# Will this change to a Trainium2 kernel pass its check?

The kernel runs 3 model parts in a row (ast, sdxl, stablelm) on the 8 cores of one Trainium2 chip. It is written with Tile and Bass and kept as a source tree under src/, which a build step joins into one file. The check builds it, runs it in the instruction-level simulator with the race detector on, and compares the outputs with a reference. The source before the change passes.

## The change

~~~diff
--- a/src/ast/attention.py
+++ b/src/ast/attention.py
@@ -9,5 +9,5 @@
     norm.to_features(env, x, D, stats, EPS, cols["g_a"], cols["b_a"], hT, busy=8 if i else 4)
     return selfattention.run(
         env, hT, x, KT, weights, REGIONS[i], mem.tile("x_mid", [TOK, D], F32), rows["b_o"],
-        bias_k=cols["b_k"], bias_q=cols["b_q"], bias_v=lambda: late["b_v"], between=lambda: keep_warm(env, BUSY[i]))
+        bias_k=cols["b_k"], bias_q=cols["b_q"], bias_v=lambda: late["b_v"], busy=BUSY[i], at_end=lambda: keep_warm(env, 4, ring="spare"))
 
--- a/src/common/arena.py
+++ b/src/common/arena.py
@@ -3,6 +3,7 @@
 RINGS = {
     "one": (0, 1, 2, 3, 4, 5, 6, 7),
     "scores": (0, 2), "turned": (4, 5), "mixed": (6, 7),
+    "spare": (0, 1, 2, 3),
     "cross": (0, 2), "cross_turned": (4, 5), "cross_mixed": (6, 7),
     "lm_product": (0, 1, 2, 3, 4, 5), "lm_turn": (6, 7),
     "lm_scores": (0, 1), "lm_turned": (2, 3), "lm_mixed": (4, 5), "lm_out": (6, 7),
--- a/src/common/attend.py
+++ b/src/common/attend.py
@@ -4,7 +4,7 @@
 TILES = CORES * TOK // P
 GROUP = 8
 FLIPPED = TILES * TOK // 2
-def self_attend(env, heads, all_, mix, second_half):
+def self_attend(env, heads, all_, mix, second_half, at_end):
     nc, mem = env.nc, env.mem
     s, top, p, turned, pT, acc, sums = {}, {}, {}, {}, {}, {}, {}
     def scores(h):
@@ -47,7 +47,7 @@
         nc.vector.tensor_tensor(out, acc[g][:TOK, :n], inv[:, :n].unsqueeze(2).to_broadcast([TOK, n, HEAD]), op=ALU.mult)
     pipeline([
         (scores, 0), (flip, 2), (lambda h: empty(h, 1), 2), (top_of, 0), (weigh, 0), (lambda h: h == 1 and second_half(), 0),
-        (lambda h: empty(h, 0), 2), (mix_in, 3)], heads)
+        (lambda h: empty(h, 0), 2), (mix_in, 3), (lambda h: h == heads - 1 and at_end(), 0)], heads)
 def turn(env, x, out, bias=None):
     nc, mem = env.nc, env.mem
     kt, t = out.shape[1], x.shape[0]
--- a/src/common/selfattention.py
+++ b/src/common/selfattention.py
@@ -1,14 +1,15 @@
 from src.common import attend, qkv, residual
 from src.common.env import BF16, P, TOK
-def run(env, hT, x, kt, weights, regions, out, row, between, bias_k=None, bias_q=None, bias_v=None, later=None):
+from src.common.warm import keep_warm
+def run(env, hT, x, kt, weights, regions, out, row, busy, at_end, bias_k=None, bias_q=None, bias_v=None, later=None):
     mem, d = env.mem, kt * P
     all_ = qkv.keys_values(env, weights["k"], weights["v"], hT, kt, regions, bias_k)
     qkv.queries(env, weights["q"], hT, kt, 0, bias_q)
     if later:
         weights["o"] = later()
-    between()
+    keep_warm(env, busy)
     mix = mem.tile("mix", [TOK, d], BF16)
-    attend.self_attend(env, 2 * kt, all_, mix, lambda: qkv.queries(env, weights["q"], hT, kt, 1, bias_q))
+    attend.self_attend(env, 2 * kt, all_, mix, lambda: qkv.queries(env, weights["q"], hT, kt, 1, bias_q), at_end)
     mixT = mem.tile("mixT", [P, kt, TOK], BF16)
     attend.turn(env, mix, mixT, bias=bias_v and bias_v())
     return residual.add_product(env, x, row, weights["o"], mixT, kt, d, out)
--- a/src/common/stream.py
+++ b/src/common/stream.py
@@ -13,7 +13,7 @@
     def __init__(self, env, base, end, in_flight=3):
         self.env, self.base, self.end, self.head = env, base, end, base
         self.sems = [env.tc.alloc_semaphore("stream%d" % i) for i in range(in_flight)]
-        self.count, self.gates, self.between = 0, [], []
+        self.count, self.gates, self.between = 0, [], {}
     def place(self, size):
         size = -(-size // ALIGN) * ALIGN
         if self.head + size > self.end:
@@ -41,8 +41,8 @@
                     after(env, env.tc.active_crit_inst, marker)
                 env.nc.sync.dma_start(out=view, in_=src).then_inc(sem, 16)
             self.gates = []
-            if self.between:
-                self.between.pop(0).issue(env.nc.sync)
+            if self.count in self.between:
+                self.between.pop(self.count).issue(env.nc.sync)
             pieces.append(((k0, k1, n0, n1), slot[:].rearrange("p (k n) -> p k n", k=k1 - k0)))
         return Weight(pieces)
     def load_again(self, dram, full, kt, n):
--- a/src/common/warm.py
+++ b/src/common/warm.py
@@ -1,6 +1,6 @@
 from src.common.env import F32, P
-def keep_warm(env, n):
-    ps = env.mem.bank([P, 512], F32)
+def keep_warm(env, n, ring="one"):
+    ps = env.mem.bank([P, 512], F32, ring=ring)
     for _ in range(n):
         env.nc.tensor.matmul(ps[:], lhsT=env.ident[:], rhs=env.fuel[:], start=True, stop=True)
 
--- a/src/schedule.py
+++ b/src/schedule.py
@@ -24,10 +24,9 @@
     vectors = ast_layer.Vectors(env, first, rest)
     sdxl, lm = sdxl_layer.Layer(env, others), stablelm_layer.Layer(env, others)
     asts = [ast_layer.Layer(env, i, vectors) for i in range(2)]
-    env.stream.between = [first, rest]
+    env.stream.between = {1: first, 6: rest, 8: others}
     lm.folded.clear()
     x, stats = asts[0].attention(x, stats)
-    others.issue(env.nc.sync)
     mem.scope = "ast0"
     x, stats = asts[0].ffn(x, stats, mem.tile("x_end", [TOK, AST_D], F32))
     x, stats = asts[1].attention(x, stats)
--- a/src/sdxl/memory.py
+++ b/src/sdxl/memory.py
@@ -17,7 +17,7 @@
         self.make_values()
     def turn(self):
         for k0 in range(0, MEM_KT, 8):
-            ps = self.env.mem.bank([P, 8, P], BF16)
+            ps = self.env.mem.bank([P, 8, P], BF16, ring="spare")
             for k in range(8):
                 self.env.nc.tensor.transpose(ps[:, k, :], self.src[:, k0 + k :: MEM_KT], self.env.ident[:])
             self.env.copy(self.memT[:, k0 : k0 + 8, :], ps[:], "act" if k0 else "dve")
@@ -26,7 +26,7 @@
         self.env.net.gather(out, own, "R p f -> S p R f")
         return out
     def make_keys(self):
-        ps = self.env.mem.bank([P, MEM_PAIRS, P], F32)
+        ps = self.env.mem.bank([P, MEM_PAIRS, P], F32, ring="spare")
         for m in range(MEM_PAIRS):
             for k in range(MEM_KT):
                 self.env.nc.tensor.matmul(ps[:, m, :], lhsT=self.w_k.at(k, m * P, (m + 1) * P), rhs=self.memT[:, k, :], start=k == 0, stop=k == MEM_KT - 1)
@@ -34,7 +34,7 @@
         self.env.nc.scalar.copy(own[:], ps[:])
         self.keys = self.share(own[:].rearrange("p m t -> p (m t)"), 0).rearrange("p r (m t) -> p r m t", t=P)
     def make_values(self):
-        ps = self.env.mem.bank([P, WIDE], F32)
+        ps = self.env.mem.bank([P, WIDE], F32, ring="spare")
         for k in range(MEM_KT):
             self.env.nc.tensor.matmul(ps[:], lhsT=self.memT[:, k, :], rhs=self.w_v.at(k, 0, WIDE), start=k == 0, stop=k == MEM_KT - 1)
         own = self.env.mem.tile("own_cv", [P, WIDE], BF16)
--- a/src/sdxl/plan.py
+++ b/src/sdxl/plan.py
@@ -2,11 +2,11 @@
 from src.sdxl.config import D, KT, MEM_D, MEM_PAIRS, MINE
 STAGES = ["sdxl." + s for s in ("norm", "qkv", "attend", "out", "cq", "cross", "co", "gate_up", "down")]
 def buffers():
-    first_use = "sdxl.qkv"
+    first_use = "sdxl.attend"
     table = (
         ("cols", 4 * 70, 1, "setup", "sdxl.gate_up"), ("direct", 2 * 60, 1, "setup", "sdxl.norm"), ("packed", 2 * P, 1, "setup", "sdxl.norm"),
         ("b_o", 2 * D, 1, "setup", "sdxl.out"), ("b_co", 2 * D, 1, "setup", "sdxl.co"), ("b_down", 2 * D, 1, "setup", "sdxl.down"),
-        ("mem_in", 2 * MEM_D, 1, "ast1.up", "sdxl.qkv"), ("memT", 2 * MEM_D, 1, first_use, "sdxl.qkv"),
+        ("mem_in", 2 * MEM_D, 1, "sdxl.norm", "sdxl.out"), ("memT", 2 * MEM_D, 1, first_use, "sdxl.out"),
         ("own_ck", 2 * MEM_PAIRS * P, 1, first_use, "sdxl.cross"), ("own_cv", 2 * MEM_PAIRS * P, 1, first_use, "sdxl.cross"),
         ("x_self", 4 * D, 1, "sdxl.out", "sdxl.co"), ("x_cross", 4 * D, 1, "sdxl.co", "sdxl.down"),
         ("z", 2 * D, 1, "sdxl.norm", "sdxl.gate_up"), ("hT", 2 * KT * TOK, 1, "sdxl.norm", "sdxl.gate_up"),
--- a/src/sdxl/self_attention.py
+++ b/src/sdxl/self_attention.py
@@ -5,10 +5,12 @@
     return {n: env.stream.load(env.ins["sdxl_w_" + n], SQUARE_CUTS) for n in names}
 def run(env, x, stats, source, cols, row):
     mem, weights = env.mem, load(env, "kvq")
-    source.load()
     hT = mem.tile("hT", [P, KT, TOK], BF16)
     norm.to_features(env, x, D, stats, EPS, cols["g_a"], cols["b_a"], hT)
+    def later():
+        w_o = load(env, "o")["o"]
+        source.load()
+        return w_o
     return selfattention.run(
-        env, hT, x, KT, weights, ("r0", "r1"), mem.tile("x_self", [TOK, D], F32), row, between=source.make,
-        later=lambda: load(env, "o")["o"])
+        env, hT, x, KT, weights, ("r0", "r1"), mem.tile("x_self", [TOK, D], F32), row, busy=14, at_end=source.make, later=later)
 
--- a/src/stablelm/layer.py
+++ b/src/stablelm/layer.py
@@ -19,11 +19,11 @@
         self.folded.load()
         self.w_o = self.env.stream.load(self.env.ins["stablelm_w_o"], CUTS, run=PAIRS)
     def aside(self, n):
-        if n == 4:
+        if n == 3:
             self.scoped(self.load)
             self.scoped(self.folded.weights)
-        if n >= 5:
-            for u in range(6 * (n - 5), 6 * (n - 4)):
+        if n >= 4:
+            for u in range(5 * (n - 4), 5 * (n - 3)):
                 self.scoped(lambda: self.folded.fold(u))
     def run(self, x, stats, send_y1):
         env, t, self.env.mem.scope = self.env, self.tables, "lm"
~~~

## Review

In what order does src/schedule.py issue the layers, the vectors and the aside work?

~~~text
$ cat -n src/schedule.py | sed -n '1,43p'
1	from src.ast import layer as ast_layer
2	from src.ast.config import D as AST_D
3	from src.common import acttables, consts, plan
4	from src.common.arena import Arena
5	from src.common.env import BF16, F32, SBUF_BYTES, TOK, Env
6	from src.common.exchange import Net
7	from src.common.small import Small
8	from src.common.stream import Stream
9	from src.sdxl import layer as sdxl_layer
10	from src.sdxl.config import D as SDXL_D
11	from src.stablelm import layer as stablelm_layer
12	from src.stablelm.config import D as LM_D
13	def run(stack, tc, ins, outs):
14	    env = Env(tc, ins, outs)
15	    mem = env.mem = Arena(stack, tc, plan.buffers(), plan.stages())
16	    env.stream = Stream(env, mem.end, SBUF_BYTES)
17	    print("weight ring:", SBUF_BYTES - mem.end, "bytes")
18	    env.net = Net(env, stack, plan.REGIONS, plan.RESULTS, plan.EXCHANGES)
19	    stack.enter_context(tc.manual_schedule())
20	    acttables.use(env, acttables.EXP)
21	    first, rest, others = Small(env, "small0"), Small(env, "small1"), Small(env, "small2")
22	    consts.build(env)
23	    x, stats = ast_layer.enter(env)
24	    vectors = ast_layer.Vectors(env, first, rest)
25	    sdxl, lm = sdxl_layer.Layer(env, others), stablelm_layer.Layer(env, others)
26	    asts = [ast_layer.Layer(env, i, vectors) for i in range(2)]
27	    env.stream.between = [first, rest]
28	    lm.folded.clear()
29	    x, stats = asts[0].attention(x, stats)
30	    others.issue(env.nc.sync)
31	    mem.scope = "ast0"
32	    x, stats = asts[0].ffn(x, stats, mem.tile("x_end", [TOK, AST_D], F32))
33	    x, stats = asts[1].attention(x, stats)
34	    lm.scoped(lm.tables.prepare)
35	    mem.scope = "ast"
36	    y0 = mem.tile("y0", [TOK, SDXL_D], BF16)
37	    _, stats = asts[1].ffn(x, stats, y0)
38	    mem.scope = "lm"
39	    y1 = mem.tile("x2", [TOK, LM_D], BF16)
40	    stats = sdxl.run(
41	        y0, stats, y1, at_queries=lambda: lm.scoped(lm.tables.build),
42	        at_gates=lambda: env.net.result("y0", y0[:, :AST_D], outs[0])(), aside=lm.aside)
43	    lm.run(y1, stats, lambda: env.net.result("y1", y1[:, :SDXL_D], outs[1]))
~~~

Line 27 sets the stream's between list to first and rest, line 30 issues others after the first attention, and line 19 sets a manual schedule. How does src/common/stream.py count loads, gate slots and pop the between entries?

~~~text
$ cat -n src/common/stream.py | sed -n '1,59p'
1	from src.common.env import BF16, P
2	from src.common.order import after
3	ALIGN = 64
4	class Weight:
5	    def __init__(self, pieces):
6	        self.pieces = pieces
7	    def at(self, k, c0, c1, step=1):
8	        for (k0, k1, n0, n1), view in self.pieces:
9	            if k0 <= k < k1 and n0 <= c0 and c1 <= n1:
10	                return view[:, k - k0, c0 - n0 : c1 - n0 : step]
11	        raise KeyError((k, c0, c1))
12	class Stream:
13	    def __init__(self, env, base, end, in_flight=3):
14	        self.env, self.base, self.end, self.head = env, base, end, base
15	        self.sems = [env.tc.alloc_semaphore("stream%d" % i) for i in range(in_flight)]
16	        self.count, self.gates, self.between = 0, [], []
17	    def place(self, size):
18	        size = -(-size // ALIGN) * ALIGN
19	        if self.head + size > self.end:
20	            self.head = self.base
21	        at, self.head = self.head, self.head + size
22	        return at
23	    def load(self, dram, cuts, run=None):
24	        env, kt = self.env, dram.shape[0] // P
25	        run = run or kt
26	        tiled = dram.rearrange("(r p i) n -> p r i n", p=P, i=run)
27	        pieces = []
28	        for k0, k1, n0, n1 in cuts:
29	            n = (k1 - k0) * (n1 - n0)
30	            slot = env.mem.pool.tile([P, n], BF16, name="w", offset=self.place(2 * n))
31	            view = slot[:].rearrange("p (k n) -> p k n", k=k1 - k0)
32	            if run == kt:
33	                    src = tiled[:, 0, k0:k1, n0:n1]
34	            else:
35	                view = slot[:].rearrange("p (r i n) -> p r i n", i=run, n=n1 - n0)
36	                src = tiled[:, k0 // run : k1 // run, :, n0:n1]
37	            sem = self.sems[self.count % len(self.sems)]
38	            self.count += 1
39	            with env.tc.tile_critical(name="stream", done={(sem, 16): [slot[:]]}):
40	                for marker in self.gates:
41	                    after(env, env.tc.active_crit_inst, marker)
42	                env.nc.sync.dma_start(out=view, in_=src).then_inc(sem, 16)
43	            self.gates = []
44	            if self.between:
45	                self.between.pop(0).issue(env.nc.sync)
46	            pieces.append(((k0, k1, n0, n1), slot[:].rearrange("p (k n) -> p k n", k=k1 - k0)))
47	        return Weight(pieces)
48	    def load_again(self, dram, full, kt, n):
49	        env, rest = self.env, dram.shape[0] - full * kt
50	        slot = env.mem.pool.tile([P, kt, n], BF16, name="w", offset=self.place(2 * kt * n))
51	        env.nc.gpsimd.memset(slot[64:], 0.0)
52	        sem = self.sems[self.count % len(self.sems)]
53	        self.count += 1
54	        with env.tc.tile_critical(name="stream", done={(sem, 32): [slot[:]]}):
55	            env.nc.sync.dma_start(out=slot[:full], in_=dram[: full * kt, :].rearrange("(p k) n -> p k n", k=kt)).then_inc(sem, 16)
56	            env.nc.sync.dma_start(out=slot[full : full + 1, :rest, :], in_=dram[full * kt :, :].unsqueeze(0)).then_inc(sem, 16)
57	        return Weight([((0, kt, 0, n), slot[:])])
58	    def hold_for(self, marker):
59	        self.gates.append(marker)
~~~

How does src/common/arena.py place tiles, banks and scopes, and how do the rings map to banks?

~~~text
$ cat -n src/common/arena.py | sed -n '1,50p'
1	ALIGN = 64
2	BANK = 2048
3	RINGS = {
4	    "one": (0, 1, 2, 3, 4, 5, 6, 7),
5	    "scores": (0, 2), "turned": (4, 5), "mixed": (6, 7),
6	    "cross": (0, 2), "cross_turned": (4, 5), "cross_mixed": (6, 7),
7	    "lm_product": (0, 1, 2, 3, 4, 5), "lm_turn": (6, 7),
8	    "lm_scores": (0, 1), "lm_turned": (2, 3), "lm_mixed": (4, 5), "lm_out": (6, 7),
9	}
10	def place(buffers, stages):
11	    at = {name: i for i, name in enumerate(stages)}
12	    placed, offsets = [], {}
13	    order = sorted(buffers, key=lambda key: -buffers[key][0])
14	    for key in order:
15	        size, copies, first, last = buffers[key]
16	        size = -(-size // ALIGN) * ALIGN
17	        born, dies = at[first], at[last]
18	        assert born <= dies, key
19	        offsets[key] = []
20	        for _ in range(copies):
21	            taken = sorted((o, o + n) for o, n, b, d in placed if b <= dies and born <= d)
22	            spot = 0
23	            for lo, hi in taken:
24	                if spot + size <= lo:
25	                    break
26	                spot = max(spot, hi)
27	            placed.append((spot, size, born, dies))
28	            offsets[key].append(spot)
29	    return offsets, max(o + n for o, n, _, _ in placed)
30	class Arena:
31	    def __init__(self, stack, tc, buffers, stages):
32	        self.offsets, self.end = place(buffers, stages)
33	        self.limits = {key: entry[0] for key, entry in buffers.items()}
34	        self.turn, self.ring_turn = dict.fromkeys(self.offsets, 0), dict.fromkeys(RINGS, 0)
35	        self.scope = ""
36	        self.pool = stack.enter_context(tc.sbuf_pool(name="arena", bufs=1))
37	        self.psum = stack.enter_context(tc.psum_pool(name="banks", bufs=1))
38	    def tile(self, name, shape, dtype):
39	        key = (self.scope, name) if (self.scope, name) in self.offsets else ("", name)
40	        size = 4 if "32" in str(dtype) else 2
41	        for n in shape[1:]:
42	            size *= n
43	        assert size <= self.limits[key], (key, size, self.limits[key])
44	        spots = self.offsets[key]
45	        self.turn[key] += 1
46	        return self.pool.tile(shape, dtype, name=name, offset=spots[(self.turn[key] - 1) % len(spots)])
47	    def bank(self, shape, dtype, ring="one"):
48	        places = RINGS[ring]
49	        self.ring_turn[ring] += 1
50	        return self.psum.tile(shape, dtype, name=ring, offset=BANK * places[(self.ring_turn[ring] - 1) % len(places)])
~~~

Stream line 38 counts pieces across cuts and line 45 issues one entry after each of the first pieces; arena lines 10 to 29 place buffers by stage lifetimes, while line 50 places banks by ring. When does src/sdxl/memory.py allocate mem_in, memT and its banks?

~~~text
$ cat -n src/sdxl/memory.py | sed -n '1,47p'
1	from src.common.env import BF16, CORES, F32, HEAD, P
2	from src.sdxl.config import MEM_D, MEM_KT, MEM_PAIRS
3	import concourse.bass as bass
4	WIDE = MEM_PAIRS * P
5	class Memory:
6	    def __init__(self, env):
7	        self.env = env
8	    def load(self):
9	        env, first = self.env, (self.env.nc.sync.partition_id() % 5) * WIDE
10	        self.src = env.mem.tile("mem_in", [P, MEM_D], BF16)
11	        env.nc.sync.dma_start(out=self.src[:], in_=env.ins["sdxl_mem"][:, :])
12	        self.w_k, self.w_v = (env.stream.load(env.ins["sdxl_w_c" + n][:, bass.ds(first, WIDE)], [(0, MEM_KT, 0, WIDE)]) for n in "kv")
13	    def make(self):
14	        self.memT = self.env.mem.tile("memT", [P, MEM_KT, P], BF16)
15	        self.turn()
16	        self.make_keys()
17	        self.make_values()
18	    def turn(self):
19	        for k0 in range(0, MEM_KT, 8):
20	            ps = self.env.mem.bank([P, 8, P], BF16)
21	            for k in range(8):
22	                self.env.nc.tensor.transpose(ps[:, k, :], self.src[:, k0 + k :: MEM_KT], self.env.ident[:])
23	            self.env.copy(self.memT[:, k0 : k0 + 8, :], ps[:], "act" if k0 else "dve")
24	    def share(self, own, at):
25	        out = self.env.net.region("r4", CORES * WIDE, at=at).rearrange("p (r f) -> p r f", r=CORES)
26	        self.env.net.gather(out, own, "R p f -> S p R f")
27	        return out
28	    def make_keys(self):
29	        ps = self.env.mem.bank([P, MEM_PAIRS, P], F32)
30	        for m in range(MEM_PAIRS):
31	            for k in range(MEM_KT):
32	                self.env.nc.tensor.matmul(ps[:, m, :], lhsT=self.w_k.at(k, m * P, (m + 1) * P), rhs=self.memT[:, k, :], start=k == 0, stop=k == MEM_KT - 1)
33	        own = self.env.mem.tile("own_ck", [P, MEM_PAIRS, P], BF16)
34	        self.env.nc.scalar.copy(own[:], ps[:])
35	        self.keys = self.share(own[:].rearrange("p m t -> p (m t)"), 0).rearrange("p r (m t) -> p r m t", t=P)
36	    def make_values(self):
37	        ps = self.env.mem.bank([P, WIDE], F32)
38	        for k in range(MEM_KT):
39	            self.env.nc.tensor.matmul(ps[:], lhsT=self.memT[:, k, :], rhs=self.w_v.at(k, 0, WIDE), start=k == 0, stop=k == MEM_KT - 1)
40	        own = self.env.mem.tile("own_cv", [P, WIDE], BF16)
41	        self.env.nc.scalar.copy(own[:], ps[:])
42	        self.values = self.share(own[:], CORES * WIDE)
43	    def key(self, pair):
44	        return self.keys[:, pair // MEM_PAIRS, pair % MEM_PAIRS, :]
45	    def value(self, h):
46	        at = HEAD * (h % (2 * MEM_PAIRS))
47	        return self.values[:, h // (2 * MEM_PAIRS), at : at + HEAD]
~~~

What buffers does src/sdxl/plan.py declare, and from which stage to which stage does each live?

~~~text
$ cat -n src/sdxl/plan.py | sed -n '1,21p'
1	from src.common.env import CORES, P, TOK
2	from src.sdxl.config import D, KT, MEM_D, MEM_PAIRS, MINE
3	STAGES = ["sdxl." + s for s in ("norm", "qkv", "attend", "out", "cq", "cross", "co", "gate_up", "down")]
4	def buffers():
5	    first_use = "sdxl.qkv"
6	    table = (
7	        ("cols", 4 * 70, 1, "setup", "sdxl.gate_up"), ("direct", 2 * 60, 1, "setup", "sdxl.norm"), ("packed", 2 * P, 1, "setup", "sdxl.norm"),
8	        ("b_o", 2 * D, 1, "setup", "sdxl.out"), ("b_co", 2 * D, 1, "setup", "sdxl.co"), ("b_down", 2 * D, 1, "setup", "sdxl.down"),
9	        ("mem_in", 2 * MEM_D, 1, "ast1.up", "sdxl.qkv"), ("memT", 2 * MEM_D, 1, first_use, "sdxl.qkv"),
10	        ("own_ck", 2 * MEM_PAIRS * P, 1, first_use, "sdxl.cross"), ("own_cv", 2 * MEM_PAIRS * P, 1, first_use, "sdxl.cross"),
11	        ("x_self", 4 * D, 1, "sdxl.out", "sdxl.co"), ("x_cross", 4 * D, 1, "sdxl.co", "sdxl.down"),
12	        ("z", 2 * D, 1, "sdxl.norm", "sdxl.gate_up"), ("hT", 2 * KT * TOK, 1, "sdxl.norm", "sdxl.gate_up"),
13	        ("kT", KT * TOK, 2, "sdxl.qkv", "sdxl.attend"), ("v", D, 2, "sdxl.qkv", "sdxl.attend"),
14	        ("p", 2 * CORES * TOK, 4, "sdxl.attend", "sdxl.attend"), 
15	        ("p8", 2 * 8 * P, 2, "sdxl.cross", "sdxl.cross"), ("pT8", 2 * 8 * TOK, 2, "sdxl.cross", "sdxl.cross"),
16	        ("mix", 2 * D, 1, "sdxl.attend", "sdxl.co"), ("mixT", 2 * KT * TOK, 1, "sdxl.attend", "sdxl.co"),
17	        ("hid", 2 * MINE // P * CORES * TOK, 1, "sdxl.gate_up", "sdxl.down"),
18	        ("gelu", 4 * 4 * TOK, 3, "sdxl.gate_up", "sdxl.gate_up"),
19	        ("part", 2 * 6 * 512, 2, "sdxl.down", "sdxl.down"), 
20	    )
21	    return {("sdxl", name): rest for name, *rest in table}
~~~

The sdxl files show that load in src/sdxl/memory.py line 11 writes mem_in on the sync queue, and that make shares keys and values through region r4 at lines 24 to 27. Hazards to weigh: reuse of r4, the mem_in placement, PSUM ring spare against scores, and the small vectors order. In src/common/attend.py, which banks and tiles do scores, flip, weigh and mix_in use, and what runs at the pipeline step where at_end is added?

~~~text
$ cat -n src/common/attend.py | sed -n '1,62p'
1	from src.common.env import ACT, ALU, AXIS, BF16, CORES, F32, HEAD, P, TOK
2	from src.common.order import pipeline
3	from src.common.warm import keep_warm
4	TILES = CORES * TOK // P
5	GROUP = 8
6	FLIPPED = TILES * TOK // 2
7	def self_attend(env, heads, all_, mix, second_half):
8	    nc, mem = env.nc, env.mem
9	    s, top, p, turned, pT, acc, sums = {}, {}, {}, {}, {}, {}, {}
10	    def scores(h):
11	        s[h] = mem.bank([TOK, 2, 512], F32, ring="scores")
12	        query = env.queries[:, h // 2, h % 2, :]
13	        for j in range(2):
14	            nc.tensor.matmul(s[h][:, j, :384], lhsT=query, rhs=all_.key(h // 2, 4 * j, 4 * j + 4), start=True, stop=True)
15	    def top_of(h):
16	        if h % GROUP == 0:
17	            sums[h // GROUP] = mem.tile("sums", [TOK, GROUP], F32)
18	        top[h] = mem.tile("top", [TOK, 1], F32)
19	        nc.vector.tensor_reduce(out=top[h][:], in_=s[h][:, :, :384], axis=AXIS.XY, op=ALU.max, negate=True)
20	    def weigh(h):
21	        p[h] = mem.tile("p", [TOK, TILES, CORES, 16], BF16)
22	        nc.scalar.activation(
23	            p[h][:].rearrange("q i (b r) j -> q b r i j", b=2), s[h][:, :, :384].rearrange("q b (r i j) -> q b r i j", r=4, i=TILES),
24	            ACT.Exp, bias=top[h][:], accum_out=sums[h // GROUP][:, h % GROUP : h % GROUP + 1])
25	    def flip(h):
26	        bank = mem.bank([P, 512], F32, ring="turned")
27	        nc.tensor.matmul(bank[:, FLIPPED:], lhsT=env.ident[:], rhs=env.fuel[:, FLIPPED:], start=True, stop=True)
28	        turned[h] = bank[:].bitcast(BF16)[:, : TILES * TOK].rearrange("p (i t) -> p i t", t=TOK)
29	        for i in range(TILES):
30	            nc.tensor.transpose(turned[h][:, i, :], p[h][:, i].rearrange("q r j -> q (r j)"), env.ident[:TOK, :TOK])
31	        pT[h] = env.wide[h % 3]
32	    def empty(h, odd):
33	        if h % 2 == odd:
34	            env.copy(pT[h][:, :, :TOK], turned[h], "act" if odd else "dve")
35	    def mix_in(h):
36	        g, i = divmod(h, GROUP)
37	        if i == 0:
38	            acc[g] = mem.bank([P, GROUP, HEAD], F32, ring="mixed")
39	        for t in range(TILES):
40	            nc.tensor.matmul(acc[g][:, i, :], lhsT=pT[h][:, t, :], rhs=all_.value(t, h), start=t == 0, stop=t == TILES - 1)
41	        if i == GROUP - 1 or h == heads - 1:
42	            leave(g, i + 1)
43	    def leave(g, n):
44	        inv, h0 = mem.tile("inv", [TOK, GROUP], F32), GROUP * g
45	        nc.vector.reciprocal(inv[:, :n], sums[g][:, :n])
46	        out = mix[:, HEAD * h0 : HEAD * (h0 + n)].rearrange("q (h e) -> q h e", e=HEAD)
47	        nc.vector.tensor_tensor(out, acc[g][:TOK, :n], inv[:, :n].unsqueeze(2).to_broadcast([TOK, n, HEAD]), op=ALU.mult)
48	    pipeline([
49	        (scores, 0), (flip, 2), (lambda h: empty(h, 1), 2), (top_of, 0), (weigh, 0), (lambda h: h == 1 and second_half(), 0),
50	        (lambda h: empty(h, 0), 2), (mix_in, 3)], heads)
51	def turn(env, x, out, bias=None):
52	    nc, mem = env.nc, env.mem
53	    kt, t = out.shape[1], x.shape[0]
54	    keep_warm(env, 3)
55	    ps = mem.bank([P, kt, t], BF16)
56	    for k in range(kt):
57	        nc.tensor.transpose(ps[:, k, :], x[:, k::kt], env.ident[:t, :t])
58	    keep_warm(env, 3)
59	    if bias is None:
60	        nc.scalar.copy(out[:], ps[:])
61	    else:
62	        nc.vector.tensor_tensor(out[:], ps[:], bias.unsqueeze(2).to_broadcast([P, kt, t]), op=ALU.add)
~~~

Attend lines 48 to 50 order the steps, and the ring named spare overlaps scores banks 0 to 3. How many pieces do the loads of src/ast/attention.py have before each column or row is read?

~~~text
$ cat -n src/ast/attention.py | sed -n '1,12p'
1	from src.ast.config import BUSY, D, EPS, KT, REGIONS, WHOLE
2	from src.common import norm, selfattention
3	from src.common.env import BF16, F32, P, TOK
4	from src.common.warm import keep_warm
5	def run(env, i, x, stats, cols, late, rows):
6	    mem = env.mem
7	    weights = {n: env.stream.load(env.ins["ast_w_" + n][i], WHOLE) for n in "kvqo"}
8	    hT = mem.tile("hT", [P, KT, TOK], BF16)
9	    norm.to_features(env, x, D, stats, EPS, cols["g_a"], cols["b_a"], hT, busy=8 if i else 4)
10	    return selfattention.run(
11	        env, hT, x, KT, weights, REGIONS[i], mem.tile("x_mid", [TOK, D], F32), rows["b_o"],
12	        bias_k=cols["b_k"], bias_q=cols["b_q"], bias_v=lambda: late["b_v"], between=lambda: keep_warm(env, BUSY[i]))
~~~

Line 7 loads k, v, q and o with the cuts named WHOLE before line 9 reads g_a, and line 12 reads b_v from late; whether count 6 comes inside these loads depends on WHOLE. How many cuts do WHOLE and the other cut lists of src/ast/config.py hold?

~~~text
$ cat -n src/ast/config.py | sed -n '1,12p'
1	LAYERS = 2
2	D = 768
3	KT = D // 128
4	HEADS = 12
5	HIDDEN = 3072
6	EPS = 1e-5
7	BUSY = (8, 20)
8	SHARDS = {"ast_x": (("core_a", "core_b", "hbm"), None)}
9	REGIONS = [("r0", "r1"), ("r2", "r3")]
10	WHOLE = [(0, KT, 0, D // 2), (0, KT, D // 2, D)]
11	UP_CUTS = [(0, KT, n, n + D) for n in range(0, HIDDEN, D)]
12	DOWN_CUTS = [(k, k + KT, 0, D) for k in range(0, HIDDEN // 128, KT)]
~~~

WHOLE at src/ast/config.py line 10 holds two cuts, so src/ast/attention.py line 7 makes four loads times two cuts, eight pieces, and counts 1, 6 and 8 all come before the lookups in lines 9 to 12. Which lines in src/ name the regions r0 to r4?

~~~text
$ grep -rnE '"r[0-4]"' src
src/sdxl/self_attention.py:12:        env, hT, x, KT, weights, ("r0", "r1"), mem.tile("x_self", [TOK, D], F32), row, between=source.make,
src/sdxl/config.py:21:DOWN_PLACES = [("r3", 0), ("r0", 0), ("r1", 0)]
src/sdxl/memory.py:25:        out = self.env.net.region("r4", CORES * WIDE, at=at).rearrange("p (r f) -> p r f", r=CORES)
src/sdxl/ffn.py:11:    halves, arrival = spreadffn.share(env, hT, KT, "r2", ARRIVAL)
src/common/plan.py:9:REGIONS = {"r0": 15360, "r1": 15360, "r2": 15360, "r3": 9216, "r4": 8192}
src/ast/config.py:9:REGIONS = [("r0", "r1"), ("r2", "r3")]
src/stablelm/enter.py:13:            half = env.net.region("r2", n, at=g * n).rearrange("p (r f) -> p r f", r=CORES)
src/stablelm/enter.py:18:    slices = env.net.region("r1", D, at=D, rows=TOK).rearrange("p (r c) -> p r c", r=CORES)
src/stablelm/attention.py:49:        part = env.net.region("r0", CORES * PAIRS * n, at=i * CORES * PAIRS * P).rearrange("p (r f) -> p r f", r=CORES)
src/stablelm/out.py:18:        every = env.net.region("r2", D, at=i * D, rows=n).rearrange("p (r c) -> p r c", r=CORES)
~~~

Region r4 is taken in src/sdxl/memory.py line 25 alone. The aside change moves load and fold one step earlier. In src/stablelm/layer.py, what does the lm layer load and when does aside call it, and what does run do with the folded result?

~~~text
$ cat -n src/stablelm/layer.py | sed -n '1,37p'
1	from src.common.vectors import Columns
2	from src.stablelm import attention, enter, qkv
3	from src.stablelm.config import CUTS, KT, PAIRS
4	from src.stablelm.fold import Folded
5	from src.stablelm.out import Output
6	from src.stablelm.tables import Tables
7	from src.common.warm import keep_warm
8	FOLDS = 3 * KT
9	class Layer:
10	    def __init__(self, env, small):
11	        self.env, env.mem.scope, self.folds = env, "lm", 0
12	        self.cols = Columns(env, small, {}, {n: env.ins["stablelm_" + n] for n in ("b_q", "b_k", "b_v")})
13	        self.folded, self.tables = Folded(env, small), Tables(env, small)
14	    def scoped(self, work):
15	        before, self.env.mem.scope = self.env.mem.scope, "lm"
16	        work()
17	        self.env.mem.scope = before
18	    def load(self):
19	        self.folded.load()
20	        self.w_o = self.env.stream.load(self.env.ins["stablelm_w_o"], CUTS, run=PAIRS)
21	    def aside(self, n):
22	        if n == 4:
23	            self.scoped(self.load)
24	            self.scoped(self.folded.weights)
25	        if n >= 5:
26	            for u in range(6 * (n - 5), 6 * (n - 4)):
27	                self.scoped(lambda: self.folded.fold(u))
28	    def run(self, x, stats, send_y1):
29	        env, t, self.env.mem.scope = self.env, self.tables, "lm"
30	        halves, slices = enter.run(env, x, stats)
31	        store_y1 = send_y1()
32	        self.cols.get("b_q")
33	        bias = self.folded.biases(self.cols.tile[:])
34	        keep_warm(env, 10)
35	        outs = qkv.run(env, self.folded.tile, halves, bias, t)
36	        store_y1()
37	        attention.run(env, *outs, t, Output(env, self.w_o, slices, t).tile)
~~~

The aside change covers 6 steps of 5 units, equal to 3*KT if KT is 10. Open: stream ring wraps. Which values of KT, MINE, WIDE, OWN, PAIRS and CUTS stand in src/stablelm/config.py?

~~~text
$ cat -n src/stablelm/config.py | sed -n '1,19p'
1	D = 2048
2	SRC = 1280
3	KT = SRC // 128
4	AGAIN = D - SRC
5	FULL = AGAIN // KT
6	OWN = 48
7	SLOTS = 7
8	TOKENS = 320
9	WIDE = SLOTS * OWN
10	HEADS = 4
11	MINE = HEADS * 64
12	PAIRS = HEADS // 2
13	TURN = 8
14	EPS = 1e-6
15	TILES = [(0, 128), (128, 256), (256, 320)]
16	NEVER = -(2.0**100)
17	EIGHTHS = ("core_a", "core_b", "hbm")
18	SHARDS = {"stablelm_w_" + n: (None, EIGHTHS) for n in "qkvo"} | {"stablelm_b_" + n: (EIGHTHS,) for n in "qkv"}
19	CUTS = [(0, D // 128, 0, MINE)]
~~~

The stablelm constants are KT 10, MINE 256, WIDE 336. Folding gives 6 steps of 5 units, 30 in all, matching 3*KT. The remaining question is the step order in src/common/order.py: does at_end at offset 0 run after weigh for the last head, and what does after() do with a marker?

~~~text
$ cat -n src/common/order.py | sed -n '1,11p'
1	from concourse import bass, mybir
2	def bare(instruction):
3	    return instruction.ins if isinstance(instruction, bass.BassInstruction) else instruction
4	def after(env, later, earlier):
5	    info = mybir.DependencyInfo(mybir.DependencyClass.Sync, mybir.DependencyReason.DATA)
6	    env.tc.add_manual_dep(bare(later), bare(earlier).name, info, reason="order")
7	def pipeline(steps, count):
8	    for tick in range(count + max(delay for _, delay in steps)):
9	        for step, delay in steps:
10	            if 0 <= tick - delay < count:
11	                step(tick - delay)
~~~

The order file answered both points: pipeline runs steps in list order per tick, so at_end follows weigh for the last head, and after adds a manual dependency on the marker. The library's own tile and collective rules were not read and stay open with small weight. Does the check on the changed kernel pass?

## Verdict

1. The change moves small loads to counts 1, 6, 8, sdxl memory work into self attention after weigh of the last head, on banks 0 to 3, and lm loads to n = 3.
2. Small groups: ast/attention.py line 7 loads four weights in two cuts each, eight pieces, before the lookups of lines 9 to 12; clear (schedule.py line 28) still precedes.
3. Banks: spare overlaps scores. pipeline (order.py lines 8 to 11) runs weigh for the last head before at_end; turned and mixed hold banks 4 to 7.
4. Region r4 is taken in memory.py line 25 alone.
5. Arena: mem_in and memT are used inside their new stages.
6. Folding: 6 steps of 5 units equal 3*KT = 30.
7. Heaviest risk: weight ring wraps. This rests in part on unread src/ast/ffn.py and stays open.
8. Open: library rules for overlapping tiles and collective waits were not read; weighed as likely sound.

Forecast: passes.

## The check

~~~text
tile_stack_ast_sdxl_stablelm.py: 42 modules, 1225 lines
Relative error of output 0 in the simulator: 3.846e-03
Relative error of output 1 in the simulator: 4.676e-03
Relative error of output 2 in the simulator: 4.823e-03
1 passed
~~~

## What the pass rests on

The changed kernel passed, as the answer stated. Its safety likely rests on the spare ring keeping to banks 0 to 3 while acc of the last group stays live in a mixed bank. How does the library describe a new tile at an offset that overlaps a live tile?

~~~text
$ grep -rnE 'overlap|manual_schedule|waiting for tile slot|released|release\(' lib/concourse/tile.py
(library or docs, not printed)
~~~

The grep pointed to lib/concourse/tile.py lines 78, 596, 751, 2147, 2149, 2724 and 2736, none of which states what an overlapping offset does. Where do the library and its stubs define tile with an offset and manual_schedule?

~~~text
$ grep -rnE 'def manual_schedule|tile slot|offset: .*int|offset=offset|waiting for tile|live range|explicit offset|program order' lib/concourse
(library or docs, not printed)
~~~

The grep pointed to lib/concourse/tile_rust.pyi line 128 for an offset argument and line 667 for manual_schedule. What do lines 120 to 195 of that stub say about a tile at an offset that overlaps an earlier one?

~~~text
$ cat -n lib/concourse/tile_rust.pyi | sed -n '118,195p'
(library or docs, not printed)
~~~

Those lines show the offset argument without a word on overlapping tiles. Do the documentation pages say what happens when a tile placed by offset covers an older tile that is still used afterwards?

~~~text
$ grep -rnE 'offset=|overlap|tile slot|still (in use|used|live)|waits? for .*release|deadlock' docs
(library or docs, not printed)
~~~

The docs grep pointed to docs/trainium-docs/programming-models/02-tile.md lines 48 to 65, where tiles placed by offset are allowed to overlap and a tile's first write is delayed for the sake of older tiles that were written on the same bytes. What does that page say of a use of the old tile after the new one was written?

~~~text
$ cat -n docs/trainium-docs/programming-models/02-tile.md | sed -n '44,72p'
(library or docs, not printed)
~~~

The page states, for tiles placed by offset, that the first write of a tile is held back until the last use of those tiles that were written earlier on its bytes, so an old tile with later program use must likely block. With spare moved to banks 4 to 7, does the first sdxl transpose of make wait on the last acc group in bank 6?

Ring spare holds banks 0 to 3, which scores has finished with when at_end runs. On banks 4 to 7, the third spare tile (after one per ast layer) is the first transpose bank of make, bank 6. The seventh mixed tile (two per ast layer, then groups 0, 1, 2 of sdxl) also takes bank 6, first written by mix_in(16) in the same tick, before at_end. The transpose waits for the last use by leave, which needs mix_in(19), placed later on the tensor engine. The build should likely report a scheduler deadlock.

~~~diff
--- a/src/common/arena.py
+++ b/src/common/arena.py
@@ -3,7 +3,7 @@
 RINGS = {
     "one": (0, 1, 2, 3, 4, 5, 6, 7),
     "scores": (0, 2), "turned": (4, 5), "mixed": (6, 7),
-    "spare": (0, 1, 2, 3),
+    "spare": (4, 5, 6, 7),
     "cross": (0, 2), "cross_turned": (4, 5), "cross_mixed": (6, 7),
     "lm_product": (0, 1, 2, 3, 4, 5), "lm_turn": (6, 7),
     "lm_scores": (0, 1), "lm_turned": (2, 3), "lm_mixed": (4, 5), "lm_out": (6, 7),
~~~

The build should be refused with a deadlock from Tile's scheduler, likely naming a wait for a tile slot in the banks pool at a spare tile of src/sdxl/memory.py; the simulator should not run.

~~~text
tile_stack_ast_sdxl_stablelm.py: 42 modules, 1225 lines
E   concourse.bass_interp.DeadlockException: Deadlock detected!
E   Tile w_2963 (needed by I-4929, InstRemoteWaitInc from src/common/stream.py:39) is waiting for a slot of tag 'offset=177024 bytes=6400 bufs=1 align_bytes=32' of pool 'arena' (bufs=1); live tiles on the bytes of that tag's free slots: w_2207.
E   Tile spare_2727 (needed by I-2728, InstMatmult from src/sdxl/memory.py:22) is waiting for a slot of tag 'offset=12288 bytes=2048 bufs=1 align_bytes=32' of pool 'banks' (bufs=1); all of that tag's slots are held by mixed_2719.
E   If the tiles on a line above must be live at the same time, raise bufs= for their tag or give some of them another tag.
E   If tiles on the same bytes must be live at the same time, give one of them other bytes, for example with offset= or a larger ring window.
Core 0 deadlocked waiting for tile slot w_2963 (space=SB, bytes=819200, tag=Some("offset=177024 bytes=6400 bufs=1 align_bytes=32_arena_95")) in I-4929
Core 0 deadlocked waiting for tile slot spare_2727 (space=PSUM, bytes=262144, tag=Some("offset=12288 bytes=2048 bufs=1 align_bytes=32_banks_98")) in I-2728
(cores stuck: [0]; every core's waits and its program are in check.log)
1 failed
~~~

## Why

In the changed kernel, which passed, `make` runs inside `self_attend` after `scores` and `weigh` of the last head, and its spare tiles lie on banks 0 to 3. The mixed tiles lie on banks 6 and 7, and `mix_in` still has three heads to process. With only the ring spare moved to banks 4 to 7, the build deadlocked: `spare_2727`, needed by the matmult of `src/sdxl/memory.py` line 22, waited at offset 12288, bank 6, held by `mixed_2719`. The message also lists `w_2963` waiting, with `w_2207` live; the runs do not isolate that wait, nor the moved vector loads, buffer lifetimes or weight ring. In these runs, writing a bank ahead of the remaining matmuls of its earlier tile failed, and writing it after that tile's last use held.

Read before the verdict: src/schedule.py:1-43, src/common/stream.py:1-59, src/common/arena.py:1-50, src/sdxl/memory.py:1-47, src/sdxl/plan.py:1-21, src/common/attend.py:1-62, src/ast/attention.py:1-12, src/ast/config.py:1-12, src/stablelm/layer.py:1-37, src/stablelm/config.py:1-19, src/common/order.py:1-11.
